# Will this change to a Trainium2 kernel pass its check?

The kernel runs 3 model parts in a row (qformer, siglip, santa) on the 8 cores of one Trainium2 chip. It is written with Tile and Bass and kept as a source tree under src/, which a build step joins into one file. The check builds it, runs it in the instruction-level simulator with the race detector on, and compares the outputs with a reference. The source before the change passes.

## The change

~~~diff
--- a/src/common/exchange.py
+++ b/src/common/exchange.py
@@ -23,9 +23,19 @@
                 self.cc.remote_dma(dst, src, remote_sem=self.slots[name], **route)
             total = len(sends) * bin(route["dma_engine_mask"]).count("1")
         self.cc.wait_inc(self.slots[name], total, acquire=list(self.posts[name]))
+    def to_half(self, name, sends):
+        slot = self.slots[name]
+        for arm in self.kit.tc.SwitchCoreId([mybir.EngineType.Pool], n=NODE):
+            rank = arm.logical % CORES
+            for other in range(rank % 2, CORES, 2):
+                for dst, src in sends(rank // 2):
+                    self.cc.remote_dma(dst, src, remote_sem=slot, **self.route(arm.logical, arm.logical - rank + other))
+            arrivals = [(len(sends(o // 2)), self.route(o, rank)["dma_engine_mask"]) for o in range(rank % 2, CORES, 2)]
+            total = sum(n * bin(mask).count("1") for n, mask in arrivals)
+            self.cc.wait_inc(slot, total, acquire=list(self.posts[name]))
     def to_first(self, name, sends):
         slot = self.slots[name]
-        masks = {rank: self.route(8 * 0 + rank, 0)["dma_engine_mask"] for rank in range(CORES)}
+        masks = {rank: self.route(rank, 0)["dma_engine_mask"] for rank in range(CORES)}
         for arm in self.kit.tc.SwitchCoreId([mybir.EngineType.Pool], n=NODE):
             rank = arm.logical % CORES
             for dst, src in sends(rank):
--- a/src/common/stream.py
+++ b/src/common/stream.py
@@ -21,6 +21,9 @@
                         s.wait("sp", (line, s.count[line]))
                     marks.append(s.mark(line, kit.sp.dma_start(dst, src), 16))
                 s.keep(marks, tensor)
+    def pause(self, gate):
+        with section(self.kit, "pause"):
+            self.kit.sp.wait_ge(self.kit.lines.gate, gate)
 def small(s, line, queue, loads):
     for _, dst, src in loads:
         mark = s.mark(line, s.engines[queue].dma_start(dst, src), 16)
--- a/src/qformer/close.py
+++ b/src/qformer/close.py
@@ -27,13 +27,13 @@
     for h in range(2):
         marks.append(copy(s, "dve", plan.mixT[h * 64 : (h + 1) * 64, 4:6, :], thirds[:, here, h, :, :].squeeze(1)))
     return marks
-def project(s, plan, banks, w, picked):
+def project(s, plan, banks, mix, w, picked=None):
     marks = []
     for i, at in enumerate(CHUNKS):
         out = s.kit.f32(banks[i])[:, : c.CHUNK]
-        pairs = [(plan.mixT[:, t, :], w[:, t, at]) for t in range(K)]
-        chain(s, out, pairs[:4], [picked[0]], start=False, stop=False)
-        marks.append(chain(s, out, pairs[4:], picked[1:], start=False))
+        pairs = [(mix[:, t, :], w[:, t, at]) for t in range(K)]
+        chain(s, out, pairs[:4], picked[:1] if picked else (), start=False, stop=False)
+        marks.append(chain(s, out, pairs[4:], picked[1:] if picked else (), start=False))
     return marks
 def norm(s, plan, banks, turn_banks, projected, out, columns, fill=None):
     kit, stats = s.kit, plan.stats.view(2, 128)
--- a/src/qformer/fold.py
+++ b/src/qformer/fold.py
@@ -1,4 +1,3 @@
-from src.common.matmul import copy, flips
 from src.common.norm import normalize, statistics
 from src.qformer import config as c
 from src.qformer.close import CHUNKS
@@ -16,13 +15,9 @@
     for i, at in enumerate(CHUNKS):
         done.append(s.op("dve", [centred[i], root], call, plan.y0[:, at], plan.rows[:, at], stats.rs, plan.b_m[:, at], alu.mult, alu.add))
     return marks[0], done
-def hand_over(s, plan, bank, eps, rows):
+def hand_over(s, plan, eps, rows):
     first, second = plan.y0[:, CHUNKS[0]], plan.y0[:, CHUNKS[1]]
     stats = plan.stats.view(3, 32)
     root, _ = statistics(s, stats, [first, second, first], eps, [[rows[0]], [rows[1]], []])
-    ready = normalize(s, "dve", stats, plan.xn0[:, :], plan.y0[:, :], [root])
-    out = s.kit.bf16(bank)[:, : c.TILES * 32]
-    moves = [(out[:, t * 32 : (t + 1) * 32], plan.xn0[:, t * 128 : (t + 1) * 128]) for t in range(c.TILES)]
-    flipped = flips(s, moves, [ready])
-    return copy(s, "dve", plan.xn0T[:, :], out, [flipped])
+    return normalize(s, "dve", stats, plan.xn0[:, :], plan.y0[:, :], [root])
 
--- a/src/qformer/layer.py
+++ b/src/qformer/layer.py
@@ -52,7 +52,7 @@
         close.residual(s, plan, rows, plan.b_o, rows=plan.x)
         picked = close.pick(s, plan, plan.all1_a, plan.all1_b)
         gate = s.gate(picked[0])
-        projected = close.project(s, plan, rows, plan.w_o, picked)
+        projected = close.project(s, plan, rows, plan.mixT, plan.w_o, picked)
         evacs = []
         def fill():
             evacs.extend(source.values(s, plan, m, bank, engine) for m, bank, engine in ((0, 4, "act"), (2, 5, "dve")))
@@ -69,6 +69,9 @@
         s.rest(plan.norm_a, *plan.stats.tensors, *kit.consts.close)
     stream.batch("w_v of siglip", gate)
     wires.swap("values", source.value_swap(plan))
+def to_half(plan):
+    third = lambda g: slice(g % 2 * 64, g % 2 * 64 + 64)
+    return lambda g: [(plan.mixT2[:, g, :], plan.mix2_a[:, :]), (plan.mixT2[third(g), 4 + g // 2, :], plan.mix2_b[:, :])]
 def cross_attention(kit, plan, wires):
     with section(kit, "cross_attention") as s:
         s.op("pool", (), kit.pool.tensor_copy, plan.norm_c[:, :, :], plan.norm_c16[:, :, :])
@@ -96,7 +99,7 @@
         s.banks([turned[2]], 4)
         s.rest(plan.x1T, plan.w_cq, plan.cq_a, plan.cq_b, plan.ck_a, plan.ck_b, plan.cv, plan.cp, plan.cpT)
         s.rest(plan.b_cq, plan.b_cv, plan.norm_c, plan.norm_c16, *plan.soft.tensors, kit.consts.eye, kit.consts.zeros, kit.consts.spill)
-    wires.post("mix2", [gather(plan.all2_a[:, :, :], plan.mix2_a[:, :], ROWS), gather(plan.all2_b[:, :, :], plan.mix2_b[:, :], ROWS)])
+    wires.to_half("mix2", to_half(plan))
 def feed_forward(kit, plan, wires, stream, pack):
     consts = kit.consts
     with section(kit, "feed_forward") as s:
@@ -106,9 +109,8 @@
         sums, banks = (4, 7), (5, 6, 0, 1, 2, 3)
         mlp.start(s, plan, sums)
         warm(s, 12, 3)
-        picked = close.pick(s, plan, plan.all2_a, plan.all2_b)
-        gate = s.gate(picked[0])
-        projected = close.project(s, plan, rows, plan.w_co, picked)
+        projected = close.project(s, plan, rows, plan.mixT2, plan.w_co)
+        gate = s.gate(projected[0])
         normed = close.norm(s, plan, rows, (2, 3), projected, plan.x2T, plan.norm_c, lambda: warm(s, 14, 5))
         hid = [mlp.up(s, plan, pack, 0, banks[0], normed), mlp.up(s, plan, pack, 1, banks[1])]
         mlp.residual(s, plan, sums)
@@ -123,7 +125,7 @@
         s.banks([out[0]], 4)
         s.banks([out[1]], 7)
         s.banks([hid[5]], 5, 6, 0, 1, 3)
-        s.rest(plan.x1T, plan.x2T, plan.all2_a, plan.all2_b, plan.mixT, plan.xn, plan.w_co, plan.w_up, plan.w_down, plan.hid)
+        s.rest(plan.x1T, plan.x2T, plan.mixT2, plan.xn, plan.w_co, plan.w_up, plan.w_down, plan.hid)
         s.rest(plan.b_co, plan.b_down, pack.cols, plan.norm_c, *plan.stats.tensors, *consts.close, *consts.quarter)
         s.rest(consts.zeros, consts.spill)
         s.banks([hid[5]], 2)
@@ -135,15 +137,16 @@
         warm(s, 10, 0)
         summed, rows = fold.rows(s, plan, (5, 6))
         gate = s.gate(summed)
-        warm(s, 16, 1)
-        done = fold.hand_over(s, plan, 0, after.EPS, rows)
+        warm(s, 20, 1)
+        done = fold.hand_over(s, plan, after.EPS, rows)
         s.keep(rows, plan.y0)
-        s.keep([done], plan.xn0T)
+        s.keep([done], plan.xn0)
         s.banks([done], 0, 1, 5, 6)
-        s.rest(plan.parts, plan.rows, plan.y0, plan.xn0, plan.g_m, plan.b_m, *plan.stats.tensors[:4])
-        s.rest(consts.fold, consts.eye, consts.power, consts.zeros)
+        s.rest(plan.parts, plan.rows, plan.y0, plan.g_m, plan.b_m, *plan.stats.tensors[:4])
+        s.rest(consts.fold, consts.power, consts.zeros)
     stream.batch("w_down b of siglip", gate)
-    wires.post("xn0", [gather(plan.all_xn0T[:, :, :], plan.xn0T[:, :], ROWS)])
+    wires.post("xn0", [gather(plan.all_xn0[:, :, :], plan.xn0[:, :], "R (t r) n -> S (R r) t n", t=2)])
+def rows_out(kit, plan, wires):
     wires.post("y0", [gather(plan.all_y0[:, :, :], plan.y0[:, :], "R (t r) n -> S (R r) t n", t=2)])
 def output(kit, plan):
     rows = kit.outs[0][:, :].rearrange("(t p) n -> p t n", t=2)
--- a/src/qformer/plan.py
+++ b/src/qformer/plan.py
@@ -56,7 +56,7 @@
                 "cq_b": bf(64, c.HALF),
             },
         ).values()
-        self.rows, self.xn0 = lay("act", {"rows0": ([32, c.DIM], F32), "xn0": bf(32, c.DIM)}, at=12288).values()
+        (self.rows,) = lay("act", {"rows0": ([32, c.DIM], F32)}, at=12288).values()
         self.wire(kit)
         self.vectors(kit)
     def wire(self, kit):
@@ -70,12 +70,11 @@
                 "all1_b": bf(64, 8, c.HALF),
                 "mix2_a": bf(128, c.HALF),
                 "mix2_b": bf(64, c.HALF),
-                "all2_a": bf(128, 8, c.HALF),
-                "all2_b": bf(64, 8, c.HALF),
+                "mixT2": bf(128, c.TILES, c.HALF),
                 "part": bf(128, c.DIM),
                 "parts": bf(128, c.DIM),
-                "xn0T": bf(128, c.TILES * 32),
-                "all_xn0T": bf(128, 8, c.TILES * 32),
+                "xn0": bf(32, c.DIM),
+                "all_xn0": bf(128, 2, c.DIM),
                 "y0": bf(32, c.DIM),
                 "all_y0": bf(128, 2, c.DIM),
             },
@@ -87,10 +86,9 @@
             "keys": [self.ck_a[:, 1, :], self.ck_b[:, 1, :]],
             "values": [self.cv[:, 4:8, :]],
             "mix1": [self.all1_a[:, :, :], self.all1_b[:, :, :]],
-            "mix2": [self.all2_a[:, :, :], self.all2_b[:, :, :]],
+            "mix2": [self.mixT2[:, :, :]],
             "parts": [self.parts[:, :]],
-            "xn0": [self.all_xn0T[:, :, :]],
-            "y0": [self.all_y0[:, :, :]],
+            "xn0": [self.all_xn0[:, :, :]],
         }
     def vectors(self, kit):
         row = lambda n: ([1, n], BF16)
--- a/src/santa/attention.py
+++ b/src/santa/attention.py
@@ -15,17 +15,20 @@
         marks.append(copy(s, engine, plan.kT[:, 3 * n : 3 * n + 3, : c.PAST], bank, [done]))
     return marks
 def spread(s, plan):
-    kit = s.kit
-    arrived = plan.q_in[:, :, :].rearrange("p R (h m i) -> p i m R h", h=2, i=2)
+    kit, thin = s.kit, c.THIN
+    part = lambda at: plan.received[:, :, c.COLS + at : c.COLS + at + thin]
+    row = copy(s, "act", plan.k_row[:, :].rearrange("p (R n) -> p R n", R=8), part(0))
+    values = part(thin).unsqueeze(1).to_broadcast([c.BLOCK, c.BLOCK, 8, thin])
+    v_out = copy(s, "pool", plan.v[NEW, :, 2, :].rearrange("p b (R n) -> p b R n", R=8), values)
+    heads = kit.bf16(3)[:, : c.HEADS * c.BLOCK]
+    cuts = [(heads[:, g * c.BLOCK : (g + 1) * c.BLOCK], plan.received[:, g // 2, g % 2 * 128 : g % 2 * 128 + 128]) for g in range(16)]
+    flipped = flips(s, cuts)
+    turned = kit.bf16(4)[:, : c.BLOCK]
+    key = flips(s, [(turned, plan.k_row[:, :])], [row])
+    by_pair = heads.rearrange("p (g m i) -> p i m g", g=c.HEADS, i=2)
     for i in range(2):
-        out = plan.q[:, i::2, 16 * i : 16 * i + 16].rearrange("p m (R h) -> p m R h", h=2)
-        q_out = copy(s, "dve", out, arrived[:, i, :, :, :])
-    row = copy(s, "dve", plan.k_row[:, :].rearrange("p (R n) -> p R n", R=8), plan.kv_in[:, :, : c.THIN])
-    turned = kit.bf16(4)[:, : c.BLOCK]
-    flipped = flips(s, [(turned, plan.k_row[:, :])], [row])
-    k_out = copy(s, "dve", plan.kT[:, :, c.PAST :], turned.unsqueeze(1).to_broadcast([128, c.BLOCK, c.BLOCK]), [flipped])
-    values = plan.kv_in[:, :, c.THIN :].unsqueeze(1).to_broadcast([c.BLOCK, c.BLOCK, 8, c.THIN])
-    v_out = copy(s, "pool", plan.v[NEW, :, 2, :].rearrange("p b (R n) -> p b R n", R=8), values)
+        q_out = copy(s, "dve", plan.q[:, i::2, 16 * i : 16 * i + 16], by_pair[:, i, :, :], [flipped], scale=c.SCALE)
+    k_out = copy(s, "dve", plan.kT[:, :, c.PAST :], turned.unsqueeze(1).to_broadcast([128, c.BLOCK, c.BLOCK]), [key])
     return q_out, k_out, v_out
 def scores(s, plan, spread_marks):
     kit, marks = s.kit, []
--- a/src/santa/layer.py
+++ b/src/santa/layer.py
@@ -10,31 +10,30 @@
         warm(s, 6, 4)
         project.start(s, plan)
         arrived = project.arrive(s, plan, received)
-        q_out, kv_out = project.project(s, plan, arrived)
-        s.keep([q_out], plan.q_out)
-        s.keep([kv_out], plan.kv_out)
+        sent = project.project(s, plan, arrived)
+        s.keep([sent], plan.sent)
         s.keep([blank], plan.q)
         s.banks(keys, 0, 1)
-        s.banks([q_out], 2, 4)
-        s.banks([kv_out], 3)
-        s.rest(received, plan.hT, plan.w_q, plan.w_kv, plan.b_kv, plan.k, plan.kT, plan.pack.cols)
+        s.banks([sent], 2, 4, 5, 6)
+        s.rest(received, plan.hT, plan.w, plan.b, plan.k, plan.kT, plan.pack.cols)
         s.rest(kit.consts.eye, kit.consts.ones, kit.consts.zeros)
-    wires.post("q", [scatter(plan.q_in[:, :, :], plan.q_out[:, :, :], "R p S n -> S p R n")])
-    wires.post("kv", [scatter(plan.kv_in[:, :, :], plan.kv_out[:, :], "R (S b) n -> S b R n")])
+    wires.post("qkv", [scatter(plan.received[:, :, :], plan.sent[:, :], "R (S b) n -> S b R n")])
 def attend(kit, plan, wires):
     with section(kit, "santa_attention") as s:
         warm(s, 10, 7)
         *ready, values = attention.spread(s, plan)
+        gate = s.gate(values)
         scored = attention.scores(s, plan, ready)
         warm(s, 8, 0)
         exps, last, mixed = attention.attend(s, plan, scored, values)
         s.keep([mixed], plan.mix)
-        s.banks([mixed], 0, 4)
+        s.banks([mixed], 0, 3, 4)
         s.banks([exps[1]], 5, 6)
         s.banks([last], 7)
-        s.rest(plan.q_in, plan.kv_in, plan.q, plan.k_row, plan.kT, plan.v, plan.p, plan.pT, plan.own, plan.far)
+        s.rest(plan.received, plan.q, plan.k_row, plan.kT, plan.v, plan.p, plan.pT, plan.own, plan.far)
         s.rest(*plan.soft.tensors, kit.consts.eye, kit.consts.zeros)
     wires.post("mix", [gather(plan.all_mix[:, :, :], plan.mix[:, :], ROWS)])
+    return gate
 def finish(kit, plan, wires, x):
     with section(kit, "santa_close") as s:
         close.residual(s, plan, x)
--- a/src/santa/loads.py
+++ b/src/santa/loads.py
@@ -7,16 +7,18 @@
         tile = lambda j, n: past[:, 0, j * 128 : j * 128 + n, :].rearrange("b s e -> s b e")
         parts = [(dst[:, :, j, :], tile(j, 128)) for j in range(2)]
         yield f"{name} of santa", dst, [*parts, (dst[0:64, :, 2, :], tile(2, 64))]
-    yield by_rows("w_q of santa", plan.w_q, ins["santa_w_q"])
-    rows = lambda name: ins["santa_" + name].rearrange("(k p) n -> p k n", p=128)
-    parts = [(plan.w_kv[:, :, i * c.THIN : (i + 1) * c.THIN], rows(name)) for i, name in enumerate(("w_k", "w_v"))]
-    yield "w_kv of santa", plan.w_kv, parts
+    parts, at = [], 0
+    for name in ("w_q", "w_k", "w_v"):
+        src = ins["santa_" + name].rearrange("(k p) n -> p k n", p=128)
+        parts.append((plan.w[:, :, at : at + src.shape[2]], src))
+        at += src.shape[2]
+    yield "w_qkv of santa", plan.w, parts
     yield by_rows("w_o of santa", plan.w_o, ins["santa_w_o"])
 def late_vectors(kit, plan):
     ins, pack = kit.ins, plan.pack
-    for name in ("g_a", "b_a", "b_q"):
+    for name in ("g_a", "b_a"):
         yield from pack.load_flat(name + " of santa", ins["santa_" + name])
     yield row(plan.b_o, ins["santa_b_o"])
-    for i, name in enumerate(("b_k", "b_v")):
-        yield row(plan.b_kv, ins["santa_" + name], at=i * c.THIN)
+    for name, at in (("b_q", 0), ("b_k", c.COLS), ("b_v", c.COLS + c.THIN)):
+        yield row(plan.b, ins["santa_" + name], at=at)
 
--- a/src/santa/plan.py
+++ b/src/santa/plan.py
@@ -6,7 +6,7 @@
         bf = lambda *shape: (list(shape), BF16)
         lay = kit.line_up
         for name, tensor in {
-            **lay("a4", {"t_w_q": bf(128, c.TILES, c.COLS), "t_w_kv": bf(128, c.TILES, 2 * c.THIN)}),
+            **lay("a4", {"t_w": bf(128, c.TILES, c.COLS + 2 * c.THIN)}),
             **lay("a3", {"t_k": bf(128, c.BLOCK, 3, 128), "t_v": bf(128, c.BLOCK, 3, 128)}),
             **lay("act", {"t_kT": bf(128, c.BLOCK, c.KEYS), "t_w_o": bf(128, c.TILES, c.COLS)}),
             **lay("kv", {"t_hT": bf(128, c.TILES, c.ROWS), "t_q": bf(128, c.BLOCK, 32), "k_row": bf(c.BLOCK, 128)}),
@@ -14,10 +14,8 @@
             **lay(
                 "wire",
                 {
-                    "t_q_out": bf(128, 8, 24),
-                    "t_q_in": bf(128, 8, 24),
-                    "t_kv_out": bf(c.ROWS, 2 * c.THIN),
-                    "t_kv_in": bf(c.BLOCK, 8, 2 * c.THIN),
+                    "t_sent": bf(c.ROWS, c.COLS + 2 * c.THIN),
+                    "received": bf(c.BLOCK, 8, c.COLS + 2 * c.THIN),
                     "t_mix": bf(128, c.HEADS * c.BLOCK),
                     "t_all_mix": bf(128, 8, c.HEADS * c.BLOCK),
                     "t_y2": bf(c.ROWS, c.COLS),
@@ -28,14 +26,14 @@
         }.items():
             setattr(self, name.removeprefix("t_"), tensor)
         self.pack = pack
-        rows = {"b_kv": bf(1, 2 * c.THIN), "t_b_o": bf(1, c.COLS)}
+        rows = {"t_b": bf(1, c.COLS + 2 * c.THIN), "t_b_o": bf(1, c.COLS)}
         rows |= {"own": bf(2, 32), "far": bf(2, 6, c.BLOCK), "own32": ([2, 32], F32), "far32": ([2, 6, c.BLOCK], F32)}
-        self.b_kv, self.b_o, self.own, self.far, self.own32, self.far32 = lay("vec", rows, vec_at).values()
-        self.soft = Soft(kit, "sa", "vec", vec_at + 1344, 128, 2)
-    def posts(self):
+        self.b, self.b_o, self.own, self.far, self.own32, self.far32 = lay("vec", rows, vec_at).values()
+        self.soft = Soft(kit, "sa", "vec", vec_at + 1856, 128, 2)
+    def posts(self, before):
         return {
-            "q": [self.q_in[:, :, :]],
-            "kv": [self.kv_in[:, :, :]],
+            "y1": [before.all_y1[:, :, :, :]],
+            "qkv": [self.received[:, :, :]],
             "mix": [self.all_mix[:, :, :]],
             "y2": [self.all_y2[:, :, :]],
         }
--- a/src/santa/project.py
+++ b/src/santa/project.py
@@ -1,27 +1,25 @@
-from src.common.matmul import add_col, affine_col, chain, copy
+from src.common.matmul import affine_col, chain, copy, flips
 from src.santa import config as c
+BANKS = (4, 5, 6)
+ORDER = (0, 3, 1, 2, 4, 9, 10, 5, 11, 6, 12, 7, 8, 13, 15, 14)
+def start(s, plan):
+    out, n = s.kit.f32(2)[: c.ROWS, : c.COLS + 2 * c.THIN], c.ROWS
+    s.op("pe", (), s.kit.pe.matmul, out, s.kit.consts.ones[:, :n], plan.b[:, :], start=True, stop=False)
 def arrive(s, plan, received):
-    grouped = received[:, 0:6, :].rearrange("p R (k r) -> p k R r", k=c.ONCE_TILES)
-    marks = []
-    for t in range(c.TILES):
-        engine = ("dve", "act", "dve", "pool")[t % 4]
-        out = plan.hT[:, t, :].rearrange("p (R r) -> p R r", r=16)
+    kit, marks = s.kit, {}
+    spot = lambda t: kit.bf16(BANKS[t // 3])[:, t % 3 * 128 : t % 3 * 128 + c.ROWS]
+    rows = slice(0, c.ROWS)
+    flipped = [
+        flips(s, [(spot(t), received[rows, t * 128 : (t + 1) * 128]) for t in range(3 * n, 3 * n + 3)]) for n in range(3)
+    ]
+    for t in ORDER:
+        once = t % c.ONCE_TILES
         cols = plan.pack.col("g_a of santa", t), plan.pack.col("b_a of santa", t)
-        marks.append(affine_col(s, engine, out, grouped[:, t % c.ONCE_TILES, :, :], *cols))
+        engine = ("dve", "act", "dve")[once // 3]
+        marks[t] = affine_col(s, engine, plan.hT[:, t, :], spot(once), *cols, [flipped[once // 3]])
     return marks
-def start(s, plan):
-    out = s.kit.f32(3)[: c.ROWS, : 2 * c.THIN]
-    s.op("pe", (), s.kit.pe.matmul, out, s.kit.consts.ones[:, : c.ROWS], plan.b_kv[:, :], start=True, stop=False)
 def project(s, plan, arrived):
-    kit = s.kit
-    q, kv = kit.f32(2), kit.f32(3)[: c.ROWS, : 2 * c.THIN]
-    for h in range(c.OWN):
-        cols, at = slice(h * c.HEAD, (h + 1) * c.HEAD), slice(h * c.ROWS, (h + 1) * c.ROWS)
-        q_done = chain(s, q[:, at], [(plan.w_q[:, t, cols], plan.hT[:, t, :]) for t in range(c.TILES)], each=arrived)
-    kv_done = chain(s, kv, [(plan.hT[:, t, :], plan.w_kv[:, t, :]) for t in range(c.TILES)], start=False)
-    for h in range(c.OWN):
-        at = q[:, h * c.ROWS : (h + 1) * c.ROWS].rearrange("p (s b) -> p s b", b=c.BLOCK)
-        out = plan.q_out[:, :, h * c.BLOCK : (h + 1) * c.BLOCK]
-        q_out = add_col(s, "dve", out, at, plan.pack.col("b_q of santa", h), [q_done], scale=c.SCALE)
-    return q_out, copy(s, "act", plan.kv_out[:, :], kv, [kv_done])
+    out = s.kit.f32(2)[: c.ROWS, : c.COLS + 2 * c.THIN]
+    done = chain(s, out, [(plan.hT[:, t, :], plan.w[:, t, :]) for t in ORDER], start=False, each=[arrived[t] for t in ORDER])
+    return copy(s, "dve", plan.sent[:, :], out, [done])
 
--- a/src/schedule.py
+++ b/src/schedule.py
@@ -32,7 +32,7 @@
         stream = Stream(kit, loads)
         wires = Exchange(kit, one.posts())
         start(kit, one, two, three)
-        stream.batch("w_cq")
+        stream.batch("w_o")
         qformer.self_attention(kit, one, wires)
         qformer.source_keys(kit, one, wires)
         qformer.first_close(kit, one, wires, stream)
@@ -40,16 +40,19 @@
         qformer.feed_forward(kit, one, wires, stream, two.pack)
         qformer.hand_over(kit, one, wires, stream)
         wires.close()
+        wires = Exchange(kit, two.posts(one))
+        qformer.rows_out(kit, one, wires)
+        siglip.attend(kit, two, wires, stream, one.all_xn0)
         qformer.output(kit, one)
-        wires = Exchange(kit, two.posts())
-        siglip.attend(kit, two, wires, stream, one.all_xn0T)
         siglip.feed_forward(kit, two, wires, stream, one.all_y0)
         siglip.hand_over(kit, two, wires, three)
         wires.close()
+        wires = Exchange(kit, three.posts(two))
+        siglip.rows_out(kit, two, wires)
+        santa.columns(kit, three, wires, two.all_xn3)
+        gate = santa.attend(kit, three, wires)
+        stream.pause(gate)
         siglip.output(kit, two)
-        wires = Exchange(kit, three.posts())
-        santa.columns(kit, three, wires, two.all_xn3T)
-        santa.attend(kit, three, wires)
         santa.finish(kit, three, wires, two.x2_cols)
         wires.close()
         santa.output(kit, three)
--- a/src/siglip/attention.py
+++ b/src/siglip/attention.py
@@ -4,13 +4,16 @@
 DIMS = slice(0, c.HEAD)
 UNITS = [(h, i) for h in range(c.HEADS) for i in range(2)]
 def arrive(s, plan, received):
-    grouped = received[:, :, :].rearrange("p R (k t r) -> p k t R r", k=c.ONCE_TILES, t=2)
-    marks = []
+    kit, flipped, marks = s.kit, [], []
+    banks = (0, 5, 6, 7, 3, 4)
+    for t, bank in enumerate(banks):
+        spots = kit.bf16(bank)[:, 0:256]
+        cut = slice(t * 128, (t + 1) * 128)
+        flipped.append(flips(s, [(spots[:, i * 128 : (i + 1) * 128], received[:, i, cut]) for i in range(2)]))
     for t in range(c.TILES):
-        engine = ("dve", "act")[t % 2]
-        out = plan.hT[:, t, :].rearrange("p (t R r) -> p t R r", t=2, r=16)
+        once, engine = t % c.ONCE_TILES, ("dve", "act")[t % 2]
         cols = plan.pack.col("g_a", t), plan.pack.col("b_a", t)
-        marks.append(affine_col(s, engine, out, grouped[:, t % c.ONCE_TILES, :, :, :], *cols))
+        marks.append(affine_col(s, engine, plan.hT[:, t, :], kit.bf16(banks[once])[:, 0:256], *cols, [flipped[once]]))
     return marks
 def project(s, plan, arrived):
     kit, pack = s.kit, plan.pack
@@ -22,7 +25,7 @@
     q_out = [add_col(s, "dve", plan.q[:, h, :], q[:, h * 256 : (h + 1) * 256], pack.col("b_q", h, DIMS), [q_done], c.SCALE) for h in range(2)]
     k_out = []
     for h, engine in enumerate(("act", "dve")):
-        done = chain(s, k[h], pairs(plan.w_k, h))
+        done = chain(s, k[h], pairs(plan.w_k, h), arrived[-2:])
         k_out.append(add_col(s, engine, plan.k[:, h, :], k[h], pack.col("b_k", h, DIMS), [done]))
     rows = lambda i: [(plan.hT[:, t, i * 128 : (i + 1) * 128], plan.w_v[:, t, :]) for t in range(c.TILES)]
     chain(s, v[:, 0 : c.COLS], rows(0))
--- a/src/siglip/config.py
+++ b/src/siglip/config.py
@@ -21,7 +21,6 @@
     "b_v thin": 1,
     "b_up": 6,
     **dict.fromkeys(("g_a of santa", "b_a of santa"), 16),
-    "b_q of santa": 2,
 }
 def hidden(m):
     return min(128, HIDDEN - m * 128)
--- a/src/siglip/fold.py
+++ b/src/siglip/fold.py
@@ -1,4 +1,4 @@
-from src.common.matmul import copy, flips
+from src.common.matmul import copy
 from src.common.norm import finish_statistics, normalize
 from src.siglip import config as c
 from src.siglip.close import CHUNKS
@@ -13,7 +13,7 @@
 def widen(s, plan, rows):
     copy(s, "pool", plan.y1_wide[:, : c.DIM], plan.y1[0:16, :], rows)
     return copy(s, "pool", plan.y1_wide[:, c.DIM :], plan.y1[0:16, :TWICE])
-def hand_over(s, plan, bank, eps, rows):
+def hand_over(s, plan, eps, rows):
     kit, stats = s.kit, plan.stats.view(5, 16)
     st, cuts = stats.st, (0, 448, TWICE, c.DIM)
     for i in range(3):
@@ -21,9 +21,5 @@
         seen = s.op("dve", rows, kit.dve.bn_stats, entry, chunk)
     again = s.op("dve", [seen], kit.dve.tensor_copy, st[:, 0:12], st[:, 12:24])
     root = finish_statistics(s, stats, eps, again)
-    ready = normalize(s, "dve", stats, plan.xnt[:, :], plan.y1[0:16, :], [root])
-    out = kit.bf16(bank)[:, : c.TILES * 16]
-    moves = [(out[:, t * 16 : (t + 1) * 16], plan.xnt[:, t * 128 : (t + 1) * 128]) for t in range(c.TILES)]
-    flipped = flips(s, moves, [ready])
-    return copy(s, "dve", plan.xn3T[:, :], out, [flipped])
+    return normalize(s, "dve", stats, plan.xn3[:, :], plan.y1[0:16, :], [root])
 
--- a/src/siglip/layer.py
+++ b/src/siglip/layer.py
@@ -59,18 +59,19 @@
         keys = keys_ahead.past_keys(s, next_plan, (0, 1), (6, 7), "act")
         rows = fold.rows(s, plan, (3, 4, 2))
         warm(s, 16, 0)
-        done = fold.hand_over(s, plan, 5, after.EPS, rows)
+        done = fold.hand_over(s, plan, after.EPS, rows)
         wide = fold.widen(s, plan, rows)
-        s.keep([done], plan.xn3T)
+        s.keep([done], plan.xn3)
         s.keep(rows, plan.y1)
         s.keep([wide], plan.y1_wide)
         s.banks(rows, 3, 4, 2)
-        s.banks([done], 5, 0)
+        s.banks([done], 0)
         s.banks(keys, 6, 7)
-        s.rest(plan.parts, plan.y1, plan.xnt, next_plan.k, next_plan.kT, *plan.stats.tensors[:4])
+        s.rest(plan.parts, plan.y1, next_plan.k, next_plan.kT, *plan.stats.tensors[:4])
         s.rest(kit.consts.fold, kit.consts.eye, kit.consts.power, kit.consts.zeros)
-    wires.post("xn3", [gather(plan.all_xn3T[:, :, :], plan.xn3T[:, :], "R p n -> S p R n")])
+    wires.post("xn3", [gather(plan.all_xn3[:, :], plan.xn3[:, :], "R r n -> S (R r) n")])
     wires.post("cols3", [scatter(plan.x2_cols[:, :], plan.y1_wide[:, :], "R r (S n) -> S (R r) n")])
+def rows_out(kit, plan, wires):
     wires.post("y1", [gather(plan.all_y1[:, :, :, :], plan.y1[:, :], "R (t r) n -> S t R r n", t=2)])
 def output(kit, plan):
     kit.sp.dma_start(kit.outs[1][:, :], plan.all_y1[:, :, :, :].rearrange("t R r n -> (t R r) n"))
--- a/src/siglip/plan.py
+++ b/src/siglip/plan.py
@@ -24,10 +24,10 @@
                 },
             ),
             **lay("kv", {"s_xn": bf(128, c.DIM), "hmT": bf(128, c.TILES, c.HALF), "s_hid": bf(128, c.HIDDEN_TILES, c.HALF)}),
-            **lay("row", {"x": bf(128, c.ONCE), "x1": bf(128, c.DIM), "s_xnt": bf(16, c.DIM)}),
+            **lay("row", {"x": bf(128, c.ONCE), "x1": bf(128, c.DIM)}),
             **lay("wire", {"s_mix_a": bf(128, 8, c.HALF), "s_mix_b": bf(64, 8, c.HALF), "s_all_a": bf(128, 8, c.HALF),
                            "s_all_b": bf(128, c.HALF), "s_part": bf(128, c.DIM), "s_parts": bf(128, c.DIM)}, at=20352),
-            **lay("wire", {"xn3T": bf(128, c.TILES * 16), "all_xn3T": bf(128, 8, c.TILES * 16), "x2_cols": bf(128, 256),
+            **lay("wire", {"xn3": bf(16, c.DIM), "all_xn3": bf(128, c.DIM), "x2_cols": bf(128, 256),
                            "y1_wide": bf(16, 2048), "y1": bf(32, c.DIM)}),
         }.items():
             setattr(self, name.removeprefix("s_"), tensor)
@@ -39,12 +39,12 @@
         self.soft = Soft(kit, "ss", "vec", at, 128, 4)
         self.stats = Stats(kit, "sn", "vec", at + Soft.size(4), 128, 6)
         self.end = at + Soft.size(4) + Stats.size(6)
-    def posts(self):
+    def posts(self, before):
         return {
+            "y0": [before.all_y0[:, :, :]],
             "mix3": [self.all_a[:, :, :], self.all_b[:, :]],
             "parts3": [self.parts[:, :]],
-            "xn3": [self.all_xn3T[:, :, :]],
+            "xn3": [self.all_xn3[:, :]],
             "cols3": [self.x2_cols[:, :]],
-            "y1": [self.all_y1[:, :, :, :]],
         }
 
~~~

## Review

Nothing has been printed yet beyond the change itself, which moves tiles in three plan files, adds Exchange.to_half and Stream.pause, and rewrites the order of stages in src/schedule.py. Where do the sections, the stream batches, the exchanges and the outputs stand in the source before the change?

~~~text
$ cat -n src/schedule.py | sed -n '1,67p'
1	from concourse import mybir
2	from concourse.bass import ds
3	from src.common.arena import Arena
4	from src.common.consts import Consts
5	from src.common.exchange import Exchange
6	from src.common.kit import Kit
7	from src.common.order import section
8	from src.common.stream import Stream, small
9	from src.qformer import layer as qformer
10	from src.qformer.loads import early_vectors, middle_vectors
11	from src.qformer.loads import late_vectors as qformer_vectors
12	from src.qformer.loads import source as qformer_source
13	from src.qformer.plan import Plan as QformerPlan
14	from src.santa import layer as santa
15	from src.santa.loads import late_vectors as santa_vectors
16	from src.santa.loads import source as santa_source
17	from src.santa.plan import Plan as SantaPlan
18	from src.santa.plan import constants as santa_constants
19	from src.siglip import layer as siglip
20	from src.siglip.loads import late_vectors as siglip_vectors
21	from src.siglip.loads import source as siglip_source
22	from src.siglip.plan import Plan as SiglipPlan
23	def run(tc, ins, outs):
24	    with tc.nc.sbuf_tensor("slab", [128, Arena.total()], mybir.dt.uint8):
25	        kit = Kit(tc, ins, outs, tc.nc.sbuf_base - Arena.total())
26	        kit.consts = Consts(kit)
27	        one = QformerPlan(kit)
28	        two = SiglipPlan(kit, one.end)
29	        three = SantaPlan(kit, two.end, two.pack)
30	        vectors = [*qformer_vectors(kit, one, two.pack), *siglip_vectors(kit, two), *santa_vectors(kit, three)]
31	        loads = [*qformer_source(kit, one), ("vec2", None, vectors), *siglip_source(kit, two), *santa_source(kit, three)]
32	        stream = Stream(kit, loads)
33	        wires = Exchange(kit, one.posts())
34	        start(kit, one, two, three)
35	        stream.batch("w_cq")
36	        qformer.self_attention(kit, one, wires)
37	        qformer.source_keys(kit, one, wires)
38	        qformer.first_close(kit, one, wires, stream)
39	        qformer.cross_attention(kit, one, wires)
40	        qformer.feed_forward(kit, one, wires, stream, two.pack)
41	        qformer.hand_over(kit, one, wires, stream)
42	        wires.close()
43	        qformer.output(kit, one)
44	        wires = Exchange(kit, two.posts())
45	        siglip.attend(kit, two, wires, stream, one.all_xn0T)
46	        siglip.feed_forward(kit, two, wires, stream, one.all_y0)
47	        siglip.hand_over(kit, two, wires, three)
48	        wires.close()
49	        siglip.output(kit, two)
50	        wires = Exchange(kit, three.posts())
51	        santa.columns(kit, three, wires, two.all_xn3T)
52	        santa.attend(kit, three, wires)
53	        santa.finish(kit, three, wires, two.x2_cols)
54	        wires.close()
55	        santa.output(kit, three)
56	def start(kit, one, two, three):
57	    with section(kit, "start") as s:
58	        read = s.op("dve", (), kit.dve.memset, three.own32[:, ds(kit.half["dve"], 1)], 0.0)
59	        first, rest = early_vectors(kit, one)
60	        small(s, "vec0", "act", first)
61	        small(s, "vec1", "act", [*rest, *middle_vectors(kit, one)])
62	        kit.consts.build(s)
63	        two.pack.clear(s)
64	        blank = s.op("pool", (), kit.pool.memset, three.all_y2[:, :, :], 0.0)
65	        s.keep([blank], three.all_y2)
66	        s.wait("pool", read)
67	        santa_constants(s, three)
~~~

src/schedule.py calls the stages in one order. How does src/common/stream.py consume a gate, and what does a batch release on the sp queue?

~~~text
$ cat -n src/common/stream.py | sed -n '1,35p'
1	from src.common.order import RING, section
2	class Stream:
3	    def __init__(self, kit, loads):
4	        self.kit, self.todo, self.turn = kit, list(loads), 0
5	    def batch(self, until, gate=None):
6	        kit = self.kit
7	        with section(kit, "stream") as s:
8	            if gate is not None:
9	                kit.sp.wait_ge(kit.lines.gate, gate)
10	            name = None
11	            while name != until:
12	                name, tensor, parts = self.todo.pop(0)
13	                if name.startswith("vec"):
14	                    small(s, name, "sp", parts)
15	                    continue
16	                marks = []
17	                for dst, src in parts:
18	                    line = f"load{self.turn % RING}"
19	                    self.turn += 1
20	                    if s.count.get(line):
21	                        s.wait("sp", (line, s.count[line]))
22	                    marks.append(s.mark(line, kit.sp.dma_start(dst, src), 16))
23	                s.keep(marks, tensor)
24	def small(s, line, queue, loads):
25	    for _, dst, src in loads:
26	        mark = s.mark(line, s.engines[queue].dma_start(dst, src), 16)
27	    s.keep([mark], *{id(tensor): tensor for tensor, _, _ in loads}.values())
28	def by_rows(name, tensor, src):
29	    return name, tensor, [(tensor[:, :, :], src.rearrange("(k p) n -> p k n", p=128))]
30	def by_blocks(name, tensor, src):
31	    return name, tensor, [(tensor[:, :, :], src.rearrange("(p k) n -> p k n", p=128))]
32	def row(tensor, src, at=0):
33	    rows, n = tensor.shape[0], src.shape[0]
34	    src = src.unsqueeze(0)
35	    return tensor, tensor[:, at : at + n], src if rows == 1 else src.to_broadcast([rows, n])
~~~

Lines 5 to 23 of src/common/stream.py show a batch that waits on sp for its gate, if it is given one, and then issues loads in list order until the named one; pause would issue that wait alone. Where do src/qformer/loads.py loads stand in order, and does a load named w_o, the new first stop, exist at the place needed?

~~~text
$ cat -n src/qformer/loads.py | sed -n '1,43p'
1	from src.common.stream import by_blocks, by_rows, row
2	from src.qformer import config as c
3	def early_vectors(kit, plan):
4	    ins = kit.ins
5	    rows = lambda *names: [row(getattr(plan, name), ins["qformer_" + name]) for name in names]
6	    cols = [part for name in ("b_v", "b_ck") for part in head_columns(getattr(plan, name), ins["qformer_" + name])]
7	    return rows("b_q", "b_k"), [*cols, *rows("b_o"), *columns(ins, plan.norm_a16, "a")]
8	def source(kit, plan):
9	    ins = kit.ins
10	    load = lambda order, name: order(name, getattr(plan, name), ins["qformer_" + name])
11	    mem = ins["qformer_mem"]
12	    yield "x", plan.xs, [(plan.xs[:, :, :], ins["qformer_x"].rearrange("(i p) n -> p i n", p=128))]
13	    yield from (load(by_blocks, name) for name in ("w_k", "w_q", "w_v"))
14	    yield "mem", plan.mem, [(plan.mem[:, i, :], mem[i * 128 : (i + 1) * 128, :]) for i in range(4)]
15	    yield load(by_blocks, "w_ck")
16	    yield "w_o", plan.w_o, mix_rows(plan.w_o, ins["qformer_w_o"])
17	    yield load(by_blocks, "w_cv")
18	    yield load(by_blocks, "w_cq")
19	    yield "w_co", plan.w_co, mix_rows(plan.w_co, ins["qformer_w_co"])
20	    yield load(by_blocks, "w_up")
21	    yield load(by_rows, "w_down")
22	def middle_vectors(kit, plan):
23	    for name in ("b_cq", "b_cv"):
24	        yield from head_columns(getattr(plan, name), kit.ins["qformer_" + name])
25	def late_vectors(kit, plan, pack):
26	    ins = kit.ins
27	    yield from pack.load_flat("b_up", ins["qformer_b_up"])
28	    for name in ("b_co", "b_down", "g_m", "b_m"):
29	        yield row(getattr(plan, name), ins["qformer_" + name])
30	    yield from columns(ins, plan.norm_c16, "c")
31	def head_columns(tensor, src):
32	    return [(tensor, tensor[:, 0:1], src[0:128].unsqueeze(1)), (tensor, tensor[0:64, 1:2], src[128:192].unsqueeze(1))]
33	def columns(ins, tensor, name):
34	    for i, kind in enumerate("gb"):
35	        yield tensor, tensor[:, i, :], ins[f"qformer_{kind}_{name}"].rearrange("(p k) -> p k", p=128)
36	def mix_rows(dst, src):
37	    grouped = src.rearrange("(g j) n -> j g n", j=c.COLS)
38	    pairs = src.rearrange("(j h r) n -> h r j n", h=2, r=c.COLS)
39	    return [
40	        (dst[:, 0:4, :], grouped[0:128, :, :]),
41	        (dst[0:64, 4:6, :], pairs[0, 128:192, :, :]),
42	        (dst[64:128, 4:6, :], pairs[1, 128:192, :, :]),
43	    ]
~~~

Lines 16 to 18 of src/qformer/loads.py yield w_o, then w_cv, then w_cq, so the first batch now ends before w_cv and w_cq. Does src/qformer/layer.py read w_cv before its next batch, in first_close or source_keys?

~~~text
$ cat -n src/qformer/layer.py | sed -n '1,75p'
1	from src.common.exchange import gather, scatter
2	from src.common.matmul import preload, warm
3	from src.common.order import section
4	from src.qformer import close, cross, fold, mlp, selfattn, source
5	from src.siglip import config as after
6	ROWS = "R p n -> S p R n"
7	def self_attention(kit, plan, wires):
8	    consts = kit.consts
9	    with section(kit, "self_attention") as s:
10	        selfattn.biases(s, plan)
11	        warm(s, 12, 7)
12	        turned = selfattn.turn(s, plan)
13	        scores, v_0, v_1 = selfattn.project(s, plan, turned)
14	        evacs = [source.turn(s, plan, 0, 2, "act")]
15	        exps, v_1 = selfattn.soften(s, plan, scores, v_1)
16	        def fill(h):
17	            if h == 0:
18	                evacs.append(source.turn_rest(s, plan, 0, 3, "dve"))
19	            if h == 2:
20	                evacs.append(source.turn(s, plan, 1, 7, "dve"))
21	        marks, _, mixed = selfattn.mix(s, plan, exps, (v_0, v_1), fill)
22	        out = [evac() for evac in evacs]
23	        later = [
24	            source.turn(s, plan, 2, 4, "act"),
25	            source.turn(s, plan, 3, 0, "dve"),
26	            source.turn_rest(s, plan, 2, 5, "act"),
27	        ]
28	        out += [evac() for evac in later]
29	        for mark, bank in zip(out, (2, 3, 7, 4, 0, 5)):
30	            s.banks([mark], bank)
31	        s.keep([mixed[0]], plan.mix1_a)
32	        s.keep([mixed[1]], plan.mix1_b)
33	        s.banks([mixed[0]], 6)
34	        s.banks([mixed[1]], 1)
35	        s.keep([marks[2]], plan.xs, plan.x, plan.xqT, plan.xsT, plan.w_q, plan.w_k, plan.w_v, plan.q_a, plan.q_b, plan.k_a, plan.k_b)
36	        s.keep([marks[2]], plan.v, plan.p, plan.pT, plan.b_q, plan.b_k, plan.b_v)
37	        s.rest(plan.mem, plan.memT, *plan.soft.tensors, consts.eye, consts.ones, consts.zeros)
38	    wires.post("mix1", [gather(plan.all1_a[:, :, :], plan.mix1_a[:, :], ROWS), gather(plan.all1_b[:, :, :], plan.mix1_b[:, :], ROWS)])
39	def source_keys(kit, plan, wires):
40	    with section(kit, "source_keys") as s:
41	        a, b = source.keys(s, plan, (2, 7))
42	        s.op("pool", (), kit.pool.tensor_copy, plan.norm_a[:, :, :], plan.norm_a16[:, :, :])
43	        s.keep([a], plan.ck_a)
44	        s.keep([b], plan.ck_b)
45	        s.banks([a], 2)
46	        s.banks([b], 7)
47	        s.rest(plan.memT, plan.w_ck, plan.b_ck, plan.norm_a, plan.norm_a16)
48	    wires.swap("keys", source.key_swap(plan))
49	def first_close(kit, plan, wires, stream):
50	    with section(kit, "first_close") as s:
51	        rows = (0, 1)
52	        close.residual(s, plan, rows, plan.b_o, rows=plan.x)
53	        picked = close.pick(s, plan, plan.all1_a, plan.all1_b)
54	        gate = s.gate(picked[0])
55	        projected = close.project(s, plan, rows, plan.w_o, picked)
56	        evacs = []
57	        def fill():
58	            evacs.extend(source.values(s, plan, m, bank, engine) for m, bank, engine in ((0, 4, "act"), (2, 5, "dve")))
59	        normed = close.norm(s, plan, rows, (6, 3), projected, plan.x1T, plan.norm_a, fill)
60	        out = [evac() for evac in evacs]
61	        s.keep(out, plan.cv)
62	        s.banks(out[:1], 4)
63	        s.banks(out[1:], 5)
64	        s.keep([normed[2], normed[5]], plan.x1T)
65	        s.banks([normed[2]], 6)
66	        s.banks([normed[5]], 3)
67	        s.banks([normed[2], normed[5]], 0, 1)
68	        s.rest(plan.x, plan.all1_a, plan.all1_b, plan.mixT, plan.xn, plan.w_o, plan.w_cv, plan.memT, plan.b_o)
69	        s.rest(plan.norm_a, *plan.stats.tensors, *kit.consts.close)
70	    stream.batch("w_v of siglip", gate)
71	    wires.swap("values", source.value_swap(plan))
72	def cross_attention(kit, plan, wires):
73	    with section(kit, "cross_attention") as s:
74	        s.op("pool", (), kit.pool.tensor_copy, plan.norm_c[:, :, :], plan.norm_c16[:, :, :])
75	        asked = cross.queries(s, plan, 2, ())
~~~

Which lines in src name w_cv, w_cq, w_ck or w_o, so that each reader is known?

~~~text
$ grep -rnE 'w_cv|w_cq|\bw_ck|plan\.w_o\b|stream\.batch|\.batch\(' src
src/schedule.py:35:        stream.batch("w_cq")
src/qformer/cross.py:9:        done = chain(s, at, [(plan.w_cq[:, t, cols], plan.x1T[:, t, :]) for t in range(c.TILES)])
src/qformer/layer.py:47:        s.rest(plan.memT, plan.w_ck, plan.b_ck, plan.norm_a, plan.norm_a16)
src/qformer/layer.py:55:        projected = close.project(s, plan, rows, plan.w_o, picked)
src/qformer/layer.py:68:        s.rest(plan.x, plan.all1_a, plan.all1_b, plan.mixT, plan.xn, plan.w_o, plan.w_cv, plan.memT, plan.b_o)
src/qformer/layer.py:70:    stream.batch("w_v of siglip", gate)
src/qformer/layer.py:97:        s.rest(plan.x1T, plan.w_cq, plan.cq_a, plan.cq_b, plan.ck_a, plan.ck_b, plan.cv, plan.cp, plan.cpT)
src/qformer/layer.py:130:    stream.batch("w_down a of siglip", gate)
src/qformer/layer.py:145:    stream.batch("w_down b of siglip", gate)
src/qformer/source.py:21:        done = chain(s, out, [(plan.w_ck[:, t, cols], plan.memT[:, t, :]) for t in range(K)])
src/qformer/source.py:28:        done = chain(s, out[:, i * 192 : (i + 1) * 192], [(plan.memT[:, t, at], plan.w_cv[:, t, :]) for t in range(K)])
src/qformer/plan.py:33:        self.w_ck, self.w_cv, self.w_o, self.w_co = lay(
src/qformer/plan.py:36:                "w_ck": bf(128, c.SOURCE_TILES, c.COLS),
src/qformer/plan.py:37:                "w_cv": bf(128, c.SOURCE_TILES, c.COLS),
src/qformer/plan.py:46:        self.w_cq, self.mixT, self.xn, self.x1T, self.x2T, self.hid, self.cq_a, self.cq_b = lay(
src/qformer/plan.py:49:                "w_cq": bf(128, c.TILES, c.COLS),
src/qformer/loads.py:15:    yield load(by_blocks, "w_ck")
src/qformer/loads.py:16:    yield "w_o", plan.w_o, mix_rows(plan.w_o, ins["qformer_w_o"])
src/qformer/loads.py:17:    yield load(by_blocks, "w_cv")
src/qformer/loads.py:18:    yield load(by_blocks, "w_cq")
src/santa/layer.py:45:        s.rest(x, plan.all_mix, plan.w_o, plan.b_o, kit.consts.eye, kit.consts.ones, kit.consts.zeros)
src/santa/close.py:11:    done = chain(s, out, [(mix[:, g, :], plan.w_o[:, g, :]) for g in range(c.HEADS)], start=False)
src/santa/loads.py:14:    yield by_rows("w_o of santa", plan.w_o, ins["santa_w_o"])
src/siglip/layer.py:25:    stream.batch("w_o of siglip", gate)
src/siglip/layer.py:52:        s.rest(all_y0, plan.x, plan.x1, plan.xn, plan.hmT, plan.hid, plan.all_a, plan.all_b, plan.w_o, plan.w_up, plan.w_down)
src/siglip/layer.py:55:    stream.batch("w_o of santa", gate)
src/siglip/close.py:18:        pairs = [(mix[t], plan.w_o[:, t, at]) for t in range(c.TILES)]
src/siglip/loads.py:12:    yield "w_o of siglip", plan.w_o, mix_rows(plan.w_o, ins["siglip_w_o"])
~~~

Lines 50 to 70 of src/qformer/layer.py run source.values inside first_close, and the grep puts w_cv at src/qformer/source.py line 28, while the next batch stands at line 70. Hazards: w_cv read before any load; PSUM banks of the flips; the sp pause; the moved y0 and y1 posts. What does source.values read and wait for?

~~~text
$ cat -n src/qformer/source.py | sed -n '1,34p'
1	from src.common.matmul import add_col, chain, copy, flips
2	from src.qformer import config as c
3	K = c.SOURCE_TILES
4	LOW = slice(0, 64)
5	def turn(s, plan, m, bank, engine, after=()):
6	    spots = s.kit.bf16(bank).rearrange("p (k n) -> p k n", k=8)
7	    flipped = flips(s, [(spots[:, k, :], plan.mem[:, m, k::K]) for k in range(8)], after)
8	    return lambda: copy(s, engine, plan.memT[:, 0:8, m * 128 : (m + 1) * 128], spots, [flipped])
9	def turn_rest(s, plan, m, bank, engine, after=()):
10	    spots = s.kit.bf16(bank)[:, : 6 * 128].rearrange("p (k n) -> p k n", k=3)
11	    moves = [(spots[:, k, i * 128 : (i + 1) * 128], plan.mem[:, m + i, 8 + k :: K]) for i in range(2) for k in range(3)]
12	    flipped = flips(s, moves, after)
13	    return lambda: copy(s, engine, plan.memT[:, 8:11, m * 128 : (m + 2) * 128], spots, [flipped])
14	def keys(s, plan, banks):
15	    kit, marks = s.kit, []
16	    for bank, rows, cols, dst, bias, engine in (
17	        (banks[0], slice(0, 128), slice(0, 128), plan.ck_a, plan.b_ck[:, 0:1], "dve"),
18	        (banks[1], LOW, slice(128, 192), plan.ck_b, plan.b_ck[LOW, 1:2], "act"),
19	    ):
20	        out = kit.f32(bank)[rows, :]
21	        done = chain(s, out, [(plan.w_ck[:, t, cols], plan.memT[:, t, :]) for t in range(K)])
22	        marks.append(add_col(s, engine, dst[:, 0, :], out, bias, [done]))
23	    return marks
24	def values(s, plan, m, bank, engine):
25	    out = s.kit.f32(bank)
26	    for i in range(2):
27	        at = slice((m + i) * 128, (m + i + 1) * 128)
28	        done = chain(s, out[:, i * 192 : (i + 1) * 192], [(plan.memT[:, t, at], plan.w_cv[:, t, :]) for t in range(K)])
29	    rows = plan.cv[:, m : m + 2, :].rearrange("p i n -> p (i n)")
30	    return lambda: copy(s, engine, rows, out[:, 0:384], [done])
31	def key_swap(plan):
32	    return [(plan.ck_a[:, 1, :], plan.ck_a[:, 0, :]), (plan.ck_b[:, 1, :], plan.ck_b[:, 0, :])]
33	def value_swap(plan):
34	    return [(plan.cv[:, 4:8, :], plan.cv[:, 0:4, :])]
~~~

Line 28 of src/qformer/source.py reads w_cv with no mark to wait on. What do the library and simulator sources say about reads of memory that nothing has written, at build or in the run?

~~~text
$ grep -rnE '[Uu]ninit|unwritten|never written|not (been )?written|read before|before (any|a|its) write|poison' lib/concourse
(library or docs, not printed)
~~~

Nothing printed so far tells how Tile treats a tile read before any producer. Which pages under docs speak of reads of unwritten memory, of critical sections and of their done marks?

~~~text
$ grep -rnE '[Uu]ninit|unwritten|never written|[Nn][Aa][Nn]|tile_critical|done=' docs
(library or docs, not printed)
~~~

The grep pointed to docs/trainium-docs/programming-models/02-tile.md lines 118 to 160, on critical sections and their done= argument. How does Tile order a section against earlier writers and later writers of a tile that it reads?

~~~text
$ cat -n docs/trainium-docs/programming-models/02-tile.md | sed -n '116,172p'
(library or docs, not printed)
~~~

The grep of lib/concourse listed poison fills in lib/concourse/bass_interp.py and, at line 176 of lib/concourse/timeline_sim.py, a check of uninitialised reads that is on by default. What does the interpreter raise when an engine reads bytes that hold poison?

~~~text
$ grep -rnE 'check_uninitialized_reads|UninitializedRead|uninitialized|uninitialised' lib/concourse
(library or docs, not printed)
~~~

Line 153 of the Tile page says that, given done=, Tile orders each instruction of a body behind earlier work on the tensors that it accesses. The load of w_cv is later work, so it is no source for first_close. Not shown yet: whether bass_interp_rust.pyi makes an unwritten read an error. What do its lines around 453 say?

~~~text
$ cat -n lib/concourse/bass_interp_rust.pyi | sed -n '425,482p'
(library or docs, not printed)
~~~

The change touches project in src/qformer/close.py, and norm is passed a function fill that calls source.values. Does norm call fill unconditionally, and before or after the loads at line 70 of src/qformer/layer.py?

~~~text
$ cat -n src/qformer/close.py | sed -n '1,58p'
1	from concourse.bass import ds
2	from src.common.matmul import affine_col, chain, copy, flips
3	from src.common.norm import normalize, shift, statistics
4	from src.qformer import config as c
5	K = c.TILES
6	CHUNKS = [slice(i * c.CHUNK, (i + 1) * c.CHUNK) for i in range(2)]
7	def residual(s, plan, banks, bias, rows=None, turned=None, after=()):
8	    kit = s.kit
9	    s.wait("pe", *after)
10	    for i, at in enumerate(CHUNKS):
11	        out = kit.f32(banks[i])[:, : c.CHUNK]
12	        kit.pe.matmul(out, kit.consts.ones[:, :128], bias[:, at], start=True, stop=False)
13	        if rows is not None:
14	            ins = kit.pe.matmul(out, kit.consts.eye[:, :], rows[:, at], start=False, stop=False)
15	        else:
16	            ins = turn_back(kit, out, turned, kit.consts.eye, i)
17	    return s.mark("pe", ins)
18	def turn_back(kit, out, turned, eye, i):
19	    for t in range(K):
20	        ins = kit.pe.matmul(out[:, t::K], turned[:, t, :], eye[:, 64 * i : 64 * i + 64], start=False, stop=False)
21	    return ins
22	def pick(s, plan, all_a, all_b):
23	    here = ds(s.kit.half["dve"], 1)
24	    pairs = all_a[:, :, :].rearrange("p (g t) n -> p t g n", t=2)[:, here, :, :].squeeze(1)
25	    marks = [copy(s, "dve", plan.mixT[:, 0:4, :], pairs)]
26	    thirds = all_b[:, :, :].rearrange("p (j h t) n -> p t h j n", t=2, h=2)
27	    for h in range(2):
28	        marks.append(copy(s, "dve", plan.mixT[h * 64 : (h + 1) * 64, 4:6, :], thirds[:, here, h, :, :].squeeze(1)))
29	    return marks
30	def project(s, plan, banks, w, picked):
31	    marks = []
32	    for i, at in enumerate(CHUNKS):
33	        out = s.kit.f32(banks[i])[:, : c.CHUNK]
34	        pairs = [(plan.mixT[:, t, :], w[:, t, at]) for t in range(K)]
35	        chain(s, out, pairs[:4], [picked[0]], start=False, stop=False)
36	        marks.append(chain(s, out, pairs[4:], picked[1:], start=False))
37	    return marks
38	def norm(s, plan, banks, turn_banks, projected, out, columns, fill=None):
39	    kit, stats = s.kit, plan.stats.view(2, 128)
40	    chunks = [kit.f32(bank)[:, : c.CHUNK] for bank in banks]
41	    root, _ = statistics(s, stats, chunks, c.EPS, [[m] for m in projected])
42	    shifted = shift(s, stats, root)
43	    ready = [
44	        normalize(s, "dve", stats, plan.xn[:, CHUNKS[0]], chunks[0], [root]),
45	        normalize(s, "act", stats, plan.xn[:, CHUNKS[1]], chunks[1], [shifted]),
46	    ]
47	    if fill:
48	        fill()
49	    marks = []
50	    for i, engine in enumerate(("dve", "act")):
51	        bank = kit.bf16(turn_banks[i])
52	        spots = [bank[:, t * 128 : (t + 1) * 128] for t in range(3)]
53	        flipped = flips(s, [(spots[t], plan.xn[:, 3 * i + t :: K]) for t in range(3)], ready)
54	        for t in range(3):
55	            k = slice(3 * i + t, 3 * i + t + 1)
56	            gain, bias = columns[:, 0, k], columns[:, 1, k]
57	            marks.append(affine_col(s, engine, out[:, 3 * i + t, :], spots[t], gain, bias, [flipped]))
58	    return marks
~~~

Lines 461 to 463 of bass_interp_rust.pyi state that, by default, a read of unwritten bytes raises, and lines 47 to 48 of src/qformer/close.py call fill, which reads w_cv, ahead of the load. A build failure could still come first. The hazard that weighs most is w_cv: its read in first_close now precedes its load. Question for the check: does the changed kernel fail on that read, or does another fault come first?

## Verdict

1. The change ends the first stream.batch at w_o. Lines 16 to 18 of src/qformer/loads.py yield w_o, w_cv, w_cq, so w_cv and w_cq move to the next batch.
2. Before, the batch up to w_cq, posted ahead of self_attention, loaded w_cv. Now its load comes in the batch at line 70 of src/qformer/layer.py, after first_close.
3. In first_close, line 58 calls source.values through fill, which close.norm calls at lines 47 to 48. Line 28 of src/qformer/source.py multiplies by w_cv. Given done=, Tile orders a body's instructions behind earlier work on the tensors that they access; the load is later work. The read therefore finds unwritten bytes, which ShadowMemory raises on by default. This should fire. No other write to w_cv was seen.
4. w_cq: layer.py calls cross.queries after line 70, so its load precedes the read. Closed.
5. Open, and weighed lower: the empty done of pause, the bank use of the flips, and the moved y0 and y1 posts. Refusal by the build is the main rival.

Forecast: bad read.

## The check

~~~text
tile_stack_qformer_siglip_santa.py: 38 modules, 1720 lines
E   concourse.bass_interp.WorkerFailure: Worker process crashed during simulation: 1 (exit code 1), 2 (exit code 1), 3 (exit code 1), 4 (exit code 1), 5 (exit code 1), 6 (exit code 1), 7 (exit code 1), 8 (exit code 1)
E   Worker 1 raised RuntimeError: Attempt to read data for sbuf tensor timed_kernel/w_cv_125 (id: 36) accessed memory that's uninitialized [len(self.mem_ids) = 153]
E   caused by RuntimeError: in instruction I-880: OpDebugInfo(OpDebugInfoData { op_name: None, tensorizer_id: None, filename: Some("tile_stack_qformer_siglip_santa.py"), lineno: Some(674), bass_funcname: Some("common_matmul__chain"), kernel_name: Some("test_tile_stack_qformer_siglip_santa:timed_kernel"), 
E   (The other workers' errors are in this exception's `raised`, and on stderr.)
1 failed
~~~

## Finding the cause

The check failed in common_matmul__chain with w_cv_125 uninitialized, which is the read forecast. Do the other workers in check.log name the same tensor and read, or does another tensor stand there too?

~~~text
$ grep -rnE 'uninitialized|potentially conflicting|Worker [0-9] raised|in instruction' check.log
17:RuntimeError: in instruction I-880: OpDebugInfo(OpDebugInfoData { op_name: None, tensorizer_id: None, filename: Some("tile_stack_qformer_siglip_santa.py"), lineno: Some(674), bass_funcname: Some("common_matmul__chain"), kernel_name: Some("test_tile_stack_qformer_siglip_santa:timed_
33:RuntimeError: Attempt to read data for sbuf tensor timed_kernel/w_cv_125 (id: 36) accessed memory that's uninitialized [len(self.mem_ids) = 153]
35:RuntimeError: in instruction I-880: OpDebugInfo(OpDebugInfoData { op_name: None, tensorizer_id: None, filename: Some("tile_stack_qformer_siglip_santa.py"), lineno: Some(674), bass_funcname: Some("common_matmul__chain"), kernel_name: Some("test_tile_stack_qformer_siglip_santa:timed_
51:RuntimeError: Attempt to read data for sbuf tensor timed_kernel/w_cv_125 (id: 36) accessed memory that's uninitialized [len(self.mem_ids) = 153]
53:RuntimeError: in instruction I-880: OpDebugInfo(OpDebugInfoData { op_name: None, tensorizer_id: None, filename: Some("tile_stack_qformer_siglip_santa.py"), lineno: Some(674), bass_funcname: Some("common_matmul__chain"), kernel_name: Some("test_tile_stack_qformer_siglip_santa:timed_
69:RuntimeError: Attempt to read data for sbuf tensor timed_kernel/w_cv_125 (id: 36) accessed memory that's uninitialized [len(self.mem_ids) = 153]
71:RuntimeError: in instruction I-880: OpDebugInfo(OpDebugInfoData { op_name: None, tensorizer_id: None, filename: Some("tile_stack_qformer_siglip_santa.py"), lineno: Some(674), bass_funcname: Some("common_matmul__chain"), kernel_name: Some("test_tile_stack_qformer_siglip_santa:timed_
87:RuntimeError: Attempt to read data for sbuf tensor timed_kernel/w_cv_125 (id: 36) accessed memory that's uninitialized [len(self.mem_ids) = 153]
89:RuntimeError: in instruction I-880: OpDebugInfo(OpDebugInfoData { op_name: None, tensorizer_id: None, filename: Some("tile_stack_qformer_siglip_santa.py"), lineno: Some(674), bass_funcname: Some("common_matmul__chain"), kernel_name: Some("test_tile_stack_qformer_siglip_santa:timed_
105:RuntimeError: Attempt to read data for sbuf tensor timed_kernel/w_cv_125 (id: 36) accessed memory that's uninitialized [len(self.mem_ids) = 153]
107:RuntimeError: in instruction I-880: OpDebugInfo(OpDebugInfoData { op_name: None, tensorizer_id: None, filename: Some("tile_stack_qformer_siglip_santa.py"), lineno: Some(674), bass_funcname: Some("common_matmul__chain"), kernel_name: Some("test_tile_stack_qformer_siglip_santa:timed
123:RuntimeError: Attempt to read data for sbuf tensor timed_kernel/w_cv_125 (id: 36) accessed memory that's uninitialized [len(self.mem_ids) = 153]
[cut]
~~~

The first worker named w_cv_125 in the printed output. Does src/schedule.py now hold the batch stop w_o on one line alone, and which other batch stops follow it in src?

~~~text
$ grep -rnE '\.batch\(' src
src/schedule.py:35:        stream.batch("w_o")
src/qformer/layer.py:70:    stream.batch("w_v of siglip", gate)
src/qformer/layer.py:132:    stream.batch("w_down a of siglip", gate)
src/qformer/layer.py:147:    stream.batch("w_down b of siglip", gate)
src/siglip/layer.py:25:    stream.batch("w_o of siglip", gate)
src/siglip/layer.py:55:    stream.batch("w_o of santa", gate)
~~~

Each error line printed before the cut names w_cv_125 or common_matmul__chain, and line 35 of src/schedule.py is the first batch stop, at w_o, with the next at line 70 of src/qformer/layer.py. Does the changed kernel pass when that first batch ends at w_cv, which still leaves w_cq to the later batch?

The message names w_cv_125, uninitialized, in common_matmul__chain. The change set it off at line 35 of src/schedule.py, where the first batch now stops at w_o instead of w_cq. In src/qformer/loads.py w_cv (line 17) and w_cq (line 18) follow w_o (line 16), so both loads fall into the batch that src/qformer/layer.py posts at line 70, after the body of first_close. Inside that body line 58 calls source.values, whose chain at line 28 of src/qformer/source.py reads w_cv. Its load is traced after that read, which found the bytes of w_cv uninitialized. Ending the first batch at w_cv puts its load ahead of first_close again, while w_cq, read in cross_attention after line 70, keeps its later place behind the gate.

~~~diff
--- a/src/schedule.py
+++ b/src/schedule.py
@@ -32,7 +32,7 @@
         stream = Stream(kit, loads)
         wires = Exchange(kit, one.posts())
         start(kit, one, two, three)
-        stream.batch("w_o")
+        stream.batch("w_cv")
         qformer.self_attention(kit, one, wires)
         qformer.source_keys(kit, one, wires)
         qformer.first_close(kit, one, wires, stream)
~~~

The uninitialized read of w_cv should be gone, and w_cq should arrive through the second batch before cross_attention. The kernel likely passes; what remains open is the arrival count of to_half, the empty done of pause and the moved y0 and y1 posts.

~~~text
tile_stack_qformer_siglip_santa.py: 38 modules, 1720 lines
Relative error of output 0 in the simulator: 4.840e-03
Relative error of output 1 in the simulator: 5.903e-03
Relative error of output 2 in the simulator: 6.651e-03
1 passed
~~~

## Why

In src/schedule.py the change ended the first stream batch at w_o instead of w_cq. src/qformer/loads.py yields w_cv and w_cq after w_o, so both loads moved into the batch that src/qformer/layer.py issues after the body of first_close. That body calls source.values through fill, and its chain in src/qformer/source.py multiplies by w_cv. The first run stopped in common_matmul__chain on w_cv_125, uninitialized. Ending the first batch at w_cv, the one edit made, gave a pass, with w_cq still loaded by the later batch, ahead of cross_attention. In this kernel the read of w_cv in first_close failed when its load was traced after that section, and held when it was traced before, whether the first batch ended at w_cq, as before the change, or at w_cv.

Read before the verdict: src/schedule.py:1-67, src/common/stream.py:1-35, src/qformer/loads.py:1-43, src/qformer/layer.py:1-75, src/qformer/source.py:1-34, docs/trainium-docs/programming-models/02-tile.md:116-172, lib/concourse/bass_interp_rust.pyi:425-482, src/qformer/close.py:1-58.
